# Will this change to a Trainium2 kernel pass its check?

The kernel runs 3 model parts in a row (internlm, longf, tinymoe) on the 8 cores of one Trainium2 chip. It is written with Tile and Bass and kept as a source tree under src/, which a build step joins into one file. The check builds it, runs it in the instruction-level simulator with the race detector on, and compares the outputs with a reference. The source before the change passes.

## The change

~~~diff
--- a/src/common/memory.py
+++ b/src/common/memory.py
@@ -4,7 +4,8 @@
 X_OWN = WEIGHTS2 + 23_040
 Y_ALL = X_OWN + 2560
 PARTS = Y_ALL + 8192
-BIASES = PARTS + 6144 + 1024
+FIRST = PARTS + 6144
+BIASES = FIRST + 4096
 WORK = BIASES + 1792
 WORK_END = END
 EARLY = C
--- a/src/internlm/attention.py
+++ b/src/internlm/attention.py
@@ -4,6 +4,7 @@
 from src.common.types import BF16, F32, P
 from src.internlm.config import HEAD, QUERIES, SCALE, TILES
 BANK_TILES = 4
+LATER = (0, TILES - 1)
 def score(k, plan, i, g):
     ring = k.pairs if i < BANK_TILES else k.wide
     out = ring.take("score", [P, i + 1, P], F32)
@@ -13,28 +14,29 @@
         k.nc.tensor.matmul(out[:, first:last, :], lhsT=query, rhs=keys[:, first:last, :], start=True, stop=last <= i)
     chain(k.nc, out[:, i, :], [(k.consts.ident[:], k.consts.upto[:])], start=False)
     return out
+def score_heads(k, plan, i):
+    plan.scores[i] = [score(k, plan, i, g)[:].rearrange("t j r -> t (j r)") for g in range(QUERIES)]
 def begin_weights(k, plan, i):
-    scores = [score(k, plan, i, g)[:].rearrange("t j r -> t (j r)") for g in range(QUERIES)]
     tiles = plan.weighted[i] = [plan.weights.take() for _ in range(QUERIES)]
     flat = [t[:].rearrange("t j r -> t (j r)")[:, : (i + 1) * P] for t in tiles]
     plan.scored[i] = flat, plan.small.take()[:]
-    exponents(k.nc, flat, scores, SCALE, plan.scored[i][1])
+    exponents(k.nc, flat, plan.scores[i], SCALE, plan.scored[i][1])
 def end_weights(k, plan, i):
     normalize(k.nc, *plan.scored[i])
 def weigh(k, plan, i):
+    score_heads(k, plan, i)
     begin_weights(k, plan, i)
     end_weights(k, plan, i)
-def flip_weights(k, plan, i):
+def flip_weights(k, plan, i, engines=("dve", "act")):
     count = i + 1
     turned = plan.weightsT.take()
-    turns = k.pairs if count == TILES else k.turns
-    for g, engine in enumerate(("dve", "act")):
-        bank = turns.take("turn", [P, count, P], BF16)
+    for g, engine in enumerate(engines):
+        bank = (k.flips if i in LATER else k.turns).take("turn", [P, count, P], BF16)
         flip(k.nc, bank, [plan.weighted[i][g][:, j, :] for j in range(count)], k.consts.ident)
         copy(k.nc, engine, turned[:, :count, g, :], bank[:])
     plan.weighted[i] = turned
 def mix_values(k, link, plan, i):
-    out = (k.sums if i == TILES - 1 else k.mixes).take("mix", [HEAD, QUERIES, P], F32)
+    out = (k.sums if i in LATER else k.mixes).take("mix", [HEAD, QUERIES, P], F32)
     chain(k.nc, out[:], [(plan.v[:, j, :], plan.weighted[i][:, j]) for j in range(i + 1)])
     mix = plan.mix.take()
     copy(k.nc, "act", mix[:], out[:])
--- a/src/internlm/loads.py
+++ b/src/internlm/loads.py
@@ -2,10 +2,10 @@
 from src.common.types import P
 from src.internlm.config import ANGLE_PARTS, CHUNKS, QUERIES, STEPS, TILES, WEIGHTS
 from src.internlm.tokens import far_columns, near_columns
-def projection_loads(k, plan, c):
+def projection_loads(k, plan, c, weights):
     size = STEPS // CHUNKS
-    for (name, _), tile in zip(WEIGHTS, plan.w[c]):
-        src = k.ins[f"internlm_{name}"][:, :].rearrange("(p s) n -> p s n", s=STEPS)
+    for w in weights:
+        tile, src = plan.w[c][w], k.ins[f"internlm_{WEIGHTS[w][0]}"][:, :].rearrange("(p s) n -> p s n", s=STEPS)
         yield Load(tile, tile[:], src[:, c * size : (c + 1) * size, :])
 def angle_loads(k, plan, part):
     rows = slice(ANGLE_PARTS[part][0] * P, (ANGLE_PARTS[part][-1] + 1) * P)
@@ -15,11 +15,13 @@
     x = [Load(plan.x[i], plan.x[i][:], k.ins["internlm_x"][i * P : (i + 1) * P, :]) for i in range(TILES)]
     yield Load(plan.gain_row, plan.gain_row[:], k.ins["internlm_g_a"][:].unsqueeze(0), "scalar")
     yield x[0]
-    yield from projection_loads(k, plan, 0)
+    yield from projection_loads(k, plan, 0, (1, 2))
     yield x[1]
+    yield from projection_loads(k, plan, 1, (1, 2))
     yield from angle_loads(k, plan, 0)
-    yield from projection_loads(k, plan, 1)
     yield x[2]
+    yield from projection_loads(k, plan, 0, (0,))
+    yield from projection_loads(k, plan, 1, (0,))
     yield from angle_loads(k, plan, 1)
     yield from x[3:]
 def output_loads(k, plan, core):
--- a/src/internlm/plan.py
+++ b/src/internlm/plan.py
@@ -1,5 +1,5 @@
 from src.common.arena import A, B, C, D, Ring
-from src.common.memory import GATHERED, WORK, WORK_END, X_OWN, Y_ALL
+from src.common.memory import FIRST, GATHERED, WORK, WORK_END, X_OWN, Y_ALL
 from src.common.types import BF16, CORES, F32, P
 from src.internlm.config import ANGLE_PARTS, CHUNKS, FAR_COLUMNS, HEAD, NEAR_COLUMNS, PACK, QUERIES, STEPS, TILES, TURNED, WEIGHTS, WIDTH
 class Plan:
@@ -7,13 +7,13 @@
         a = k.arena
         tiles = range(TILES)
         self.x = [a.sbuf("x", [P, WIDTH], BF16, C + 4096 * i, "load-attn1") for i in tiles]
-        size, at, self.w = STEPS // CHUNKS, C + 20_480, []
-        for c in range(CHUNKS):
-            self.w.append([])
-            for name, width in WEIGHTS:
-                self.w[c].append(a.sbuf(name, [P, size, width], BF16, at, "load-attn1"))
-                at += size * width * 2
+        s, self.w = k.area(C + 20_480, C + 36_864), [[None] * len(WEIGHTS) for _ in range(CHUNKS)]
+        for w in (1, 2, 0):
+            for c in range(CHUNKS):
+                name, width = WEIGHTS[w]
+                self.w[c][w] = s.take(name, [P, STEPS // CHUNKS, width], BF16, "load-attn1" if w else "load-attn2")
         self.xT = Ring(a, "xT", [P, STEPS, P], BF16, D, 2, "attn1")
+        self.first_xT = a.sbuf("first_xT", [P, STEPS, P], BF16, FIRST, "attn1-attn2")
         self.mix_all = [a.sbuf("mix_all", [P, CORES, QUERIES, P], BF16, GATHERED + 4096 * i, "load-proj1") for i in tiles]
         s = k.area(D + 28_672, D + 36_864)
         self.w_near = s.take("w_near", [P, CORES, QUERIES, NEAR_COLUMNS], BF16, "load-proj1")
@@ -37,6 +37,7 @@
         ]
         self.root = s.take("root", [P, TILES], F32, "load-attn1")
         self.mean_square = s.take("mean_square", [P, TILES], F32, "load-attn1")
+        self.squares = s.take("squares", [P, 2], F32, "load-attn1")
         self.raw = s.ring("raw", [P, TURNED, HEAD], BF16, 1, "attn1")
         self.qk = s.ring("qk", [P, TURNED, HEAD], BF16, 1, "attn1")
         self.part = s.ring("part", [P, 2, TURNED, HEAD], BF16, 1, "attn1")
@@ -46,7 +47,8 @@
         self.weightsT = s.ring("weightsT", [P, TILES, QUERIES, P], BF16, 1, "attn1")
         self.small = s.ring("small", [P, 4, QUERIES], F32, 4, "attn1")
         self.mix = s.ring("mix", [P, QUERIES, P], BF16, 3, "attn1")
-        self.scaled, self.flipped, self.projected, self.heads, self.scored, self.weighted = {}, {}, {}, {}, {}, {}
+        self.scaled, self.flipped, self.projected, self.raws, self.heads = {}, {}, {}, {}, {}
+        self.scores, self.scored, self.weighted = {}, {}, {}
     def angles_of(self, i):
         part = next(n for n, tiles in enumerate(ANGLE_PARTS) if i in tiles)
         return [t[:, i - ANGLE_PARTS[part][0], :] for t in self.angles[part]]
--- a/src/internlm/qkv.py
+++ b/src/internlm/qkv.py
@@ -1,37 +1,45 @@
 from src.common.evac import copy, scaled
 from src.common.pe import flip
 from src.common.types import ALU, BF16, F32, P
-from src.internlm.config import CHUNKS, HEAD, QKV, STEPS, TURNED
-def project(k, plan, i, steps):
-    if steps[0] == 0:
-        plan.projected[i] = k.heads.take("qkv", [P, QKV], F32)
-    out, xT, size = plan.projected[i], plan.flipped[i], STEPS // CHUNKS
-    for s in steps:
-        at = 0
-        for tile in plan.w[s // size]:
-            width = tile.shape[-1]
-            start, stop = (s, at) == (0, 0), s == STEPS - 1 and at + width == QKV
-            rhs = tile[:, s % size, :]
-            k.nc.tensor.matmul(out[:, at : at + width], lhsT=xT[:, s, :], rhs=rhs, start=start, stop=stop, skip_group_check=True)
-            at += width
-def turn_heads(k, plan, i):
-    nc = k.nc
-    root, qkv = plan.root[:, i : i + 1], plan.projected[i]
-    raw, part, qk = plan.raw.take(), plan.part.take(), plan.qk.take()
-    scaled(nc, "act", raw[:].rearrange("t h e -> t (h e)"), qkv[:, 0 : TURNED * HEAD], root)
-    scaled(nc, "act", plan.v[:, i, :], qkv[:, TURNED * HEAD :], root)
-    pairs, straight, crossed, out = (t.rearrange("t h (two e) -> t h two e", two=2) for t in (raw[:], part[:, 0], part[:, 1], qk[:]))
+from src.internlm.config import CHUNKS, HEAD, QKV, QUERIES, STEPS, TURNED, WEIGHTS
+QUERY, KEY = range(QUERIES), range(QUERIES, TURNED)
+SIZE = STEPS // CHUNKS
+def spot(weight):
+    at = sum(width for _, width in WEIGHTS[:weight])
+    return slice(at, at + WEIGHTS[weight][1])
+def open_bank(k, plan, i):
+    plan.projected[i] = k.heads.take("qkv", [P, QKV], F32)
+def project(k, plan, i, chunk, weights, start, stop):
+    out, xT = plan.projected[i], plan.flipped[i]
+    for n in range(SIZE):
+        for w in weights:
+            first, last = (n, w) == (0, weights[0]), (n, w) == (SIZE - 1, weights[-1])
+            rhs = plan.w[chunk][w][:, n, :]
+            lhsT = xT[:, chunk * SIZE + n, :]
+            k.nc.tensor.matmul(out[:, spot(w)], lhsT=lhsT, rhs=rhs, start=start and first, stop=stop and last, skip_group_check=True)
+def scale_heads(k, plan, i, heads=range(TURNED)):
+    some, root, qkv = slice(heads[0], heads[-1] + 1), plan.root[:, i : i + 1], plan.projected[i]
+    raw = plan.raws[i] = plan.raw.take()
+    wide = qkv[:, heads[0] * HEAD : (heads[-1] + 1) * HEAD]
+    scaled(k.nc, "act", raw[:, some].rearrange("t h e -> t (h e)"), wide, root)
+    if heads[-1] == KEY[0]:
+        scaled(k.nc, "act", plan.v[:, i, :], qkv[:, TURNED * HEAD :], root)
+def turn_heads(k, plan, i, heads=range(TURNED)):
+    nc, count, some = k.nc, len(heads), slice(heads[0], heads[-1] + 1)
+    raw, part, qk = plan.raws[i], plan.part.take(), plan.qk.take()
+    views = (raw[:, some], part[:, 0, some], part[:, 1, some], qk[:, some])
+    pairs, straight, crossed, out = (t.rearrange("t h (two e) -> t h two e", two=2) for t in views)
     cos, sin = plan.angles_of(i)
-    cos = cos.unsqueeze(1).unsqueeze(1).to_broadcast([P, TURNED, 2, HEAD // 2])
-    sin = sin.unsqueeze(1).to_broadcast([P, TURNED, HEAD // 2])
+    cos = cos.unsqueeze(1).unsqueeze(1).to_broadcast([P, count, 2, HEAD // 2])
+    sin = sin.unsqueeze(1).to_broadcast([P, count, HEAD // 2])
     nc.vector.tensor_tensor(straight, pairs, cos, ALU.mult)
     for half in range(2):
         nc.vector.tensor_tensor(crossed[:, :, half, :], pairs[:, :, 1 - half, :], sin, ALU.mult)
     for half, op in enumerate((ALU.subtract, ALU.add)):
         nc.vector.tensor_tensor(out[:, :, half, :], straight[:, :, half, :], crossed[:, :, half, :], op)
     plan.heads[i] = qk
-def flip_heads(k, plan, i):
-    bank = k.flips.take("flip", [P, TURNED, P], BF16)
-    flip(k.nc, bank, [plan.heads[i][:, h, :] for h in range(TURNED)], k.consts.ident)
-    copy(k.nc, "dve", plan.qkT[:, i], bank[:])
+def flip_heads(k, plan, i, heads=range(TURNED)):
+    bank = k.flips.take("flip", [P, len(heads), P], BF16)
+    flip(k.nc, bank, [plan.heads[i][:, h, :] for h in heads], k.consts.ident)
+    copy(k.nc, "dve", plan.qkT[:, i, heads[0] : heads[-1] + 1], bank[:])
 
--- a/src/internlm/tokens.py
+++ b/src/internlm/tokens.py
@@ -18,14 +18,21 @@
 def scale_tokens(k, plan, i):
     plan.scaled[i] = plan.xg.take()
     k.nc.vector.tensor_tensor(plan.scaled[i][:], plan.x[i][:], plan.gain[:], ALU.mult)
+def square_half(k, plan, i, half):
+    columns = slice(half * WIDTH // 2, (half + 1) * WIDTH // 2)
+    mean_square(k.nc, plan.squares[:, half : half + 1], plan.x[i][:, columns], WIDTH, plan.junk.take()[:, columns])
+def add_squares(k, plan, i, core):
+    k.nc.gpsimd.tensor_tensor(plan.mean_square[:, i : i + 1], plan.squares[:, 0:1], plan.squares[:, 1:2], ALU.add)
+    roots(k, plan, i, core)
 def statistics(k, plan, i, core):
-    one = slice(i, i + 1)
-    mean_square(k.nc, plan.mean_square[:, one], plan.x[i][:], WIDTH, plan.junk.take()[:])
-    inverse_root(k.nc, plan.root[:, one], plan.mean_square[:, one], EPS, k.consts.half[:])
+    mean_square(k.nc, plan.mean_square[:, i : i + 1], plan.x[i][:], WIDTH, plan.junk.take()[:])
+    roots(k, plan, i, core)
+def roots(k, plan, i, core):
+    inverse_root(k.nc, plan.root[:, i : i + 1], plan.mean_square[:, i : i + 1], EPS, k.consts.half[:])
     k.nc.gpsimd.tensor_copy(plan.x_near[:, i, :], plan.x[i][:, near_columns(core)])
     k.nc.gpsimd.tensor_copy(plan.x_far[:, i, :], plan.x[i][:, far_columns(core)])
 def flip_tokens(k, plan, i):
-    xT = plan.flipped[i] = plan.xT.take()
+    xT = plan.flipped[i] = plan.xT.take() if i else plan.first_xT
     blocks = plan.scaled[i][:].rearrange("t (p s) -> t s p", s=STEPS)
     for half, engine in enumerate(("dve", "act")):
         bank = k.flips.take("flip", [P, HALF, P], BF16)
--- a/src/longf/plan.py
+++ b/src/longf/plan.py
@@ -26,11 +26,11 @@
         s = k.area(WORK, WORK_END - 1760)
         self.mix = s.take("mix2", [P, TOKENS], BF16, "attn2-ffn2")
         self.mix_all = s.take("mix2_all", [P, CORES, OWN], BF16, "attn2-ffn2")
-        self.near_wide = s.ring("near_wide", [NEAR, WIDTH], BF16, 1, "crit2")
         self.scored, self.weighted, self.flipped = {}, {}, {}
     def _near(self, k):
         s = k.area(LATE, LATE + 24_576)
         self.xT = s.ring("x2T", [P, STEPS, P], BF16, 2, "attn2-crit2")
+        self.near_wide = s.ring("near_wide", [NEAR, WIDTH], BF16, 1, "crit2")
         self.near_mix = s.take("near_mix", [P, NEAR], BF16, "attn2-crit2")
         self.near_mix_all = s.take("near_mix_all", [P, CORES, NEAR], BF16, "attn2-crit2")
         self.near_mask = s.take("near_mask", [NEAR, NEAR_TILES * P], BF16, "attn2-crit2")
--- a/src/schedule.py
+++ b/src/schedule.py
@@ -9,7 +9,6 @@
 from src.internlm import output as output1
 from src.internlm import qkv as qkv1
 from src.internlm import tokens as tokens1
-from src.internlm.config import STEPS as STEPS1
 from src.internlm.config import TILES as TILES1
 from src.internlm.plan import Plan as Plan1
 from src.longf import attention as attention2
@@ -25,8 +24,7 @@
 from src.tinymoe import tokens as tokens3
 from src.tinymoe.pipeline import Pipeline
 from src.tinymoe.plan import Plan as Plan3
-QUARTER = STEPS1 // 4
-LATER_SENDS = 13
+LATER_SENDS = 14
 class Schedule:
     def __init__(self, k):
         self.k = k
@@ -46,22 +44,41 @@
     def begin(self):
         self.load(loads1.first_loads(self.k, self.one))
         self.core, self.pool_core = self.k.nc.sync.partition_id(), self.k.nc.gpsimd.partition_id()
-        self.connect([t[:] for t in self.one.mix_all[:-1] + [self.one.y_near[i] for i in (1, 2, 3)]], 2 * TILES1 - 3, spare=LATER_SENDS)
+        self.connect([t[:] for t in self.one.mix_all[1:-1] + [self.one.y_near[i] for i in (1, 2, 3)]], 2 * TILES1 - 4, spare=LATER_SENDS)
     def internlm(self):
         k, p = self.k, self.one
+        def kv(i, c):
+            if c == 0:
+                qkv1.open_bank(k, p, i)
+            qkv1.project(k, p, i, c, (1, 2), c == 0, (i, c) == (0, 1))
+        def q(i, c):
+            if (i, c) == (0, 0):
+                qkv1.open_bank(k, p, i)
+            qkv1.project(k, p, i, c, (0,), (i, c) == (0, 0), c == 1)
         return {
             "load_w_o": lambda: self.load(loads1.output_loads(k, p, self.pool_core)),
             "stats": lambda i: tokens1.statistics(k, p, i, self.pool_core),
+            "square": lambda i, half: tokens1.square_half(k, p, i, half),
+            "add_squares": lambda i: tokens1.add_squares(k, p, i, self.pool_core),
             "flip": lambda i: tokens1.flip_tokens(k, p, i),
             "spread_gain": lambda: tokens1.spread_gain(k, p),
             "scale": lambda i: tokens1.scale_tokens(k, p, i),
-            "project": lambda i, q: qkv1.project(k, p, i, range(q * QUARTER, (q + 1) * QUARTER)),
+            "kv": kv,
+            "q": q,
+            "raise_heads": lambda i: qkv1.scale_heads(k, p, i),
+            "raise_key": lambda: qkv1.scale_heads(k, p, 0, qkv1.KEY),
+            "raise_query": lambda: qkv1.scale_heads(k, p, 0, qkv1.QUERY),
             "turn": lambda i: qkv1.turn_heads(k, p, i),
+            "turn_key": lambda: qkv1.turn_heads(k, p, 0, qkv1.KEY),
+            "turn_query": lambda: qkv1.turn_heads(k, p, 0, qkv1.QUERY),
+            "flip_key": lambda: qkv1.flip_heads(k, p, 0, qkv1.KEY),
+            "flip_query": lambda: qkv1.flip_heads(k, p, 0, qkv1.QUERY),
             "flip_heads": lambda i: qkv1.flip_heads(k, p, i),
             "weigh": lambda i: attention1.weigh(k, p, i),
             "begin_weights": lambda i: attention1.begin_weights(k, p, i),
             "end_weights": lambda i: attention1.end_weights(k, p, i),
-            "flip_weights": lambda i: attention1.flip_weights(k, p, i),
+            "flip_weights": lambda i, *engines: attention1.flip_weights(k, p, i, engines or ("dve", "act")),
+            "score": lambda i: attention1.score_heads(k, p, i),
             "mix": lambda i: attention1.mix_values(k, self.link, p, i),
             "near_out": lambda i: output1.project_near(k, self.link, p, i),
             "far_out": lambda i: output1.project_far(k, p, i),
@@ -75,8 +92,8 @@
             arrivals = (p.near_mix_all, p.near_parts, p.near_out_rows, self.one.mix_all[-1], self.one.y_near[4])
             self.connect([t[:] for t in arrivals], 5, "near")
         def last_links():
-            arrivals = (p.mix_all, p.midT_all, *p.parts, self.three.parts, self.three.y_all)
-            self.connect([*(t[:] for t in arrivals), self.one.far[:, :, :]], 8, "last")
+            arrivals = (p.mix_all, p.midT_all, *p.parts, self.three.parts, self.three.y_all, self.one.mix_all[0])
+            self.connect([*(t[:] for t in arrivals), self.one.far[:, :, :]], 9, "last")
         group = attention2.near_group()
         tile = attention2.tile_group
         near_steps = (
--- a/src/score.py
+++ b/src/score.py
@@ -10,8 +10,19 @@
 spread_gain = step("spread_gain")
 scale = step("scale")
 load_w_o = step("load_w_o")
-project = step("project")
+kv = step("kv")
+q = step("q")
+raise_heads = step("raise_heads")
+raise_key = step("raise_key")
+raise_query = step("raise_query")
 turn = step("turn")
+turn_key = step("turn_key")
+turn_query = step("turn_query")
+flip_key = step("flip_key")
+flip_query = step("flip_query")
+score = step("score")
+square = step("square")
+add_squares = step("add_squares")
 flip_heads = step("flip_heads")
 weigh = step("weigh")
 flip_weights = step("flip_weights")
@@ -63,14 +74,13 @@
 load_lower = step("load_lower")
 INTERNLM = (
     spread_gain(), wake(20), scale(0), flip(0), stats(0), load_biases(), load_rows(),
-    project(0, 0), project(0, 1), scale(1), flip(1), stats(1), scale(2), project(0, 2), project(0, 3), turn(0), load_w_o(), stats(2),
-    load_heads(), project(1, 0), project(1, 1), flip(2), project(1, 2), scale(3), flip_heads(0), weigh(0), project(1, 3),
-    turn(1), stats(3),
-    project(2, 0), project(2, 1), flip_heads(1), flip_weights(0), flip(3), weigh(1), mix(0), project(2, 2), scale(4),
-    project(2, 3), turn(2), stats(4), late_consts(),
-    project(3, 0), flip_heads(2), flip_weights(1), project(3, 1), mix(1), weigh(2), flip(4), project(3, 2), project(3, 3),
-    turn(3), flip_weights(2), project(4, 0), flip_heads(3), mix(2), weigh(3), project(4, 1), project(4, 2), project(4, 3),
-    flip_weights(3), turn(4), mix(3), near_out(1), flip_heads(4), begin_weights(4), near_out(2), end_weights(4), near_out(3),
+    kv(0, 0), scale(1), flip(1), stats(1), kv(0, 1), raise_key(), turn_key(), scale(2), load_w_o(), load_heads(),
+    kv(1, 0), kv(1, 1), flip_key(), flip(2), stats(2), q(1, 0), q(1, 1), scale(3), raise_heads(1), turn(1), kv(2, 0),
+    flip(3), stats(3), kv(2, 1), flip_heads(1), q(2, 0), score(1), begin_weights(1), q(2, 1), raise_heads(2), end_weights(1), turn(2),
+    kv(3, 0), late_consts(), kv(3, 1), flip_weights(1), scale(4), q(3, 0), flip_heads(2), mix(1), q(3, 1), raise_heads(3),
+    score(2), begin_weights(2), turn(3), square(4, 0), flip(4), flip_heads(3), end_weights(2), score(3), flip_weights(2, "act", "act"),
+    begin_weights(3), kv(4, 0), mix(2), kv(4, 1), end_weights(3), flip_weights(3), square(4, 1), add_squares(4), q(4, 0), mix(3), q(4, 1),
+    raise_heads(4), turn(4), near_out(1), flip_heads(4), score(4), begin_weights(4), near_out(2), end_weights(4), near_out(3),
 )
 CROSSING = (
     links(0), near_consts(), flip2(0), project2(0), flip2(1), flip_heads2(0), project2(1), flip2(2), mark(1),
@@ -78,20 +88,20 @@
 )
 LONGF = (
     near_attend(0), mix(4), near_attend(1), near(0), warm(2), near_attend(2), near_attend(3),
-    flip_rows(), weigh2(0), mark(2), load_small(), load_lift(0, 1, after=2), load_lift(1, after=2), near_out(4),
+    flip_rows(), weigh2(0), mark(2), load_small(), load_lift(0, 1, after=2), load_lift(1, after=2), q(0, 0), q(0, 1), raise_query(), near_out(4),
     near(1), far_out(3), near(2), far_out(2), near(3), near(4), near(5), near(6),
-    weigh2(1), flip2(3), project2(3),
-    merge_gains(), near(7), near(8), mark_sent(3), load_lower(0, after=3), load_lift(2), flip_heads2(3), far_out(4), far_out(0), near_out(0),
-    load_own(),
+    turn_query(), weigh2(1), flip2(3), project2(3),
+    merge_gains(), near(7), near(8), mark_sent(3), load_lower(0, after=3), load_lift(2), flip_heads2(3), far_out(4), flip_query(), load_own(),
+    score(0), begin_weights(0),
 )
 TINYMOE = (
-    flip3(), keep3(), far_out(1), links(1), flip_weights2(0), mix2(0), weigh2(2), flip_weights2(1), lift(0, 0), mix2(1), lift(0, 1),
-    flip_weights2(2),
-    weigh2(3), mix2(2), lift(0, 2), lift(0, 3), flip_weights2(3), mix2(3), own(0), load_lower(1), load_lift(3),
-    load_lower(2), lift(1, 0), scales(), send_far(), lift(1, 1), lift(1, 2), factors(), gate(0), lift(1, 3), gate(1),
-    spread_norm(0), spread_norm(1), lower(0), lift(2, 0), lift(2, 1), own(1), lift(2, 2), lift(2, 3), own(2), mark_sent(6),
-    load_lift(4, after=6), load_lower(3), load_lower(4), gate(2), lower(1), expert(3), own_lift(0), own_lift(1), own_lift(2),
+    flip3(), keep3(), far_out(1), end_weights(0), links(1), flip_weights2(0), mix2(0), weigh2(2), flip_weights2(1), lift(0, 0), mix2(1),
+    lift(0, 1), flip_weights2(2), weigh2(3), mix2(2), flip_weights(0), lift(0, 2), lift(0, 3), flip_weights2(3), mix2(3), own(0), mix(0),
+    load_lower(1), load_lift(3),
+    load_lower(2), lift(1, 0), scales(), lift(1, 1), lift(1, 2), factors(), gate(0), lift(1, 3), gate(1),
+    spread_norm(0), spread_norm(1), far_out(0), near_out(0), send_far(), lower(0), lift(2, 0), lift(2, 1), own(1), lift(2, 2), lift(2, 3), own(2),
+    mark_sent(6), load_lift(4, after=6), load_lower(3), load_lower(4), gate(2), lower(1), expert(3), own_lift(0), own_lift(1), own_lift(2),
     own_lower(0), own_lower(1), own(3), own_lower(2), own_lower(3), own(4),
-    store_near(1, 2, 3, 4), store_far(), expert(4), own(5), lower(4), finish(0), own(6), finish(1), finish(2),
+    store_near(1, 2, 3, 4), store_far(), expert(4), lower(4), finish(0), own(5), own(6), finish(1), finish(2),
 )
 
--- a/src/tinymoe/plan.py
+++ b/src/tinymoe/plan.py
@@ -19,9 +19,9 @@
             self.up.append(a.sbuf("up", [P, STEPS, HIDDEN], BF16, lift + MATRIX, lift_life))
             self.down.append(a.sbuf("down", [P, HIDDEN_STEPS, WIDTH], BF16, lower, lower_life))
         s = k.area(WORK + 2048, WORK_END - 1760)
+        self.hT = s.take("hT", [P, STEPS, TOKENS], BF16, "moe-moe2")
         self.gated = s.ring("gated", [P, HIDDEN_STEPS, TOKENS], F32, 2, "moe-moe2")
         self.lifted = s.ring("lifted", [P, HIDDEN_STEPS, TOKENS], F32, 2, "moe-moe2")
-        self.hT = s.take("hT", [P, STEPS, TOKENS], BF16, "moe-moe2")
         self.root = s.take("root3", [P, TOKENS], F32, "moe-moe2")
         self.factor = s.take("factor", [P, EXPERTS, TOKENS], F32, "moe-moe2")
         source = SOURCE_WIDTH // P
@@ -36,7 +36,7 @@
         self.gain_raw = s.take("gain3", [P, STEPS // 2, 2], BF16, "attn2-moe2")
         self.merged = s.take("merged", [P, 2, STEPS], F32, "attn2-moe2")
         self.gates = s.take("gates", [TOKENS, EXPERTS], BF16, "attn2-moe2")
-        s = k.area(GATHERED, GATHERED + 10_240)
+        s = k.area(GATHERED + 4096, GATHERED + 12_288)
         self.parts = s.take("parts3", [TOKENS, WIDTH], BF16, "ffn2-out")
         self.y_all = s.take("y3_all", [TOKENS, WIDTH], BF16, "ffn2-out")
         self.part = a.sbuf("part3", [TOKENS, WIDTH], BF16, C, "moe2-out")
~~~

## Review

The diff moves BIASES and adds FIRST in src/common/memory.py, shifting WORK up by 3072 bytes, and places first_xT at FIRST with a life written attn1-attn2. This look, which follows from the plan.py hunk, asks where Plan of src/internlm places its work tiles, with which sizes and lives.

~~~text
$ cat -n src/internlm/plan.py | sed -n '1,62p'
1	from src.common.arena import A, B, C, D, Ring
2	from src.common.memory import GATHERED, WORK, WORK_END, X_OWN, Y_ALL
3	from src.common.types import BF16, CORES, F32, P
4	from src.internlm.config import ANGLE_PARTS, CHUNKS, FAR_COLUMNS, HEAD, NEAR_COLUMNS, PACK, QUERIES, STEPS, TILES, TURNED, WEIGHTS, WIDTH
5	class Plan:
6	    def __init__(self, k):
7	        a = k.arena
8	        tiles = range(TILES)
9	        self.x = [a.sbuf("x", [P, WIDTH], BF16, C + 4096 * i, "load-attn1") for i in tiles]
10	        size, at, self.w = STEPS // CHUNKS, C + 20_480, []
11	        for c in range(CHUNKS):
12	            self.w.append([])
13	            for name, width in WEIGHTS:
14	                self.w[c].append(a.sbuf(name, [P, size, width], BF16, at, "load-attn1"))
15	                at += size * width * 2
16	        self.xT = Ring(a, "xT", [P, STEPS, P], BF16, D, 2, "attn1")
17	        self.mix_all = [a.sbuf("mix_all", [P, CORES, QUERIES, P], BF16, GATHERED + 4096 * i, "load-proj1") for i in tiles]
18	        s = k.area(D + 28_672, D + 36_864)
19	        self.w_near = s.take("w_near", [P, CORES, QUERIES, NEAR_COLUMNS], BF16, "load-proj1")
20	        self.w_far = s.take("w_far", [P, CORES, QUERIES, FAR_COLUMNS], BF16, "load-proj1")
21	        self.y = Ring(a, "y", [P, NEAR_COLUMNS], BF16, B + 24_576, 3, "proj1-attn2")
22	        s = k.area(X_OWN, Y_ALL)
23	        self.x_near = s.take("x_near", [P, TILES, NEAR_COLUMNS], BF16, "load-proj1")
24	        self.x_far = s.take("x_far", [P, TILES, FAR_COLUMNS], BF16, "load-proj1")
25	        self.y_near = {
26	            i: a.sbuf("y_near", [P, CORES, NEAR_COLUMNS], BF16, Y_ALL + 1536 * (i - 1), "load-attn2") for i in tiles if i
27	        }
28	        self.y_far = a.sbuf("y_far", [P, PACK], BF16, Y_ALL + 6144, "load-attn2")
29	        self.far = k.nc.dram_tensor("far", [CORES, P, PACK], BF16)
30	        self.junk = Ring(a, "junk", [P, WIDTH], BF16, A + 24_576, 1, "load-attn1")
31	        self.xg = Ring(a, "xg", [P, WIDTH], BF16, A + 28_672, 2, "load-attn1")
32	        self.gain = a.sbuf("gain", [P, WIDTH], BF16, B + 25_600, "load-attn1")
33	        self.gain_row = a.sbuf("gain_row", [1, WIDTH], BF16, B + 29_696, "load")
34	        s = k.area(WORK, WORK_END)
35	        self.angles = [
36	            [s.take(name, [P, len(part), HEAD // 2], BF16, "load-attn1") for name in ("cos", "sin")] for part in ANGLE_PARTS
37	        ]
38	        self.root = s.take("root", [P, TILES], F32, "load-attn1")
39	        self.mean_square = s.take("mean_square", [P, TILES], F32, "load-attn1")
40	        self.raw = s.ring("raw", [P, TURNED, HEAD], BF16, 1, "attn1")
41	        self.qk = s.ring("qk", [P, TURNED, HEAD], BF16, 1, "attn1")
42	        self.part = s.ring("part", [P, 2, TURNED, HEAD], BF16, 1, "attn1")
43	        self.qkT = s.take("qkT", [P, TILES, TURNED, P], BF16, "attn1")
44	        self.v = s.take("v", [P, TILES, HEAD], BF16, "attn1")
45	        self.weights = s.ring("weights", [P, TILES, P], BF16, 2, "attn1")
46	        self.weightsT = s.ring("weightsT", [P, TILES, QUERIES, P], BF16, 1, "attn1")
47	        self.small = s.ring("small", [P, 4, QUERIES], F32, 4, "attn1")
48	        self.mix = s.ring("mix", [P, QUERIES, P], BF16, 3, "attn1")
49	        self.scaled, self.flipped, self.projected, self.heads, self.scored, self.weighted = {}, {}, {}, {}, {}, {}
50	    def angles_of(self, i):
51	        part = next(n for n, tiles in enumerate(ANGLE_PARTS) if i in tiles)
52	        return [t[:, i - ANGLE_PARTS[part][0], :] for t in self.angles[part]]
~~~

Lines 34-48 place the angles, root, raw, qk, part, qkT, v, weights, weightsT, small and mix in WORK to WORK_END with a life of attn1 or load-attn1, while the diff moves tile 0's query work into LONGF and TINYMOE. This look, from the import of Ring and k.area, asks what src/common/arena.py does with a life when two tiles share bytes, and where A, B, C, D lie.

~~~text
$ cat -n src/common/arena.py | sed -n '1,80p'
1	from math import prod
2	from src.common.types import BYTES
3	SLOT = 36_864
4	A, B, C, D = (n * SLOT for n in range(4))
5	SMALL = 4 * SLOT
6	END = 212_800
7	BANK = 2048
8	PHASES = ("load", "attn1", "proj1", "attn2", "crit2", "ffn2", "moe", "moe2", "out")
9	def size_of(shape, dtype):
10	    return -(-prod(shape[1:]) * BYTES[dtype] // 32) * 32
11	class Arena:
12	    def __init__(self, tc, stack):
13	        self.pool = stack.enter_context(tc.sbuf_pool(name="arena", bufs=1))
14	        self.banks = stack.enter_context(tc.psum_pool(name="banks", bufs=1))
15	        self.spots = []
16	        self.count = 0
17	    def fresh(self, name):
18	        self.count += 1
19	        return f"{name}_{self.count}"
20	    def claim(self, name, at, size, life):
21	        first, last = (PHASES.index(x) for x in (life.split("-") * 2)[:2])
22	        assert at % 32 == 0 and at + size <= END, (name, at, size)
23	        for other, lo, hi, since, until in self.spots:
24	            clash = at < hi and lo < at + size and first <= until and since <= last
25	            assert not clash, f"{name} and {other} share bytes"
26	        self.spots.append((name, at, at + size, first, last))
27	    def put(self, name, shape, dtype, at):
28	        label = self.fresh(name)
29	        return self.pool.tile(list(shape), dtype, name=label, tag=label, offset=at)
30	    def sbuf(self, name, shape, dtype, at, life):
31	        self.claim(name, at, size_of(shape, dtype), life)
32	        return self.put(name, shape, dtype, at)
33	    def psum(self, name, shape, dtype, bank):
34	        assert bank + -(-prod(shape[1:]) * BYTES[dtype] // BANK) <= 8, name
35	        label = self.fresh(name)
36	        return self.banks.tile(list(shape), dtype, name=label, tag=label, offset=bank * BANK)
37	class Area:
38	    def __init__(self, arena, start, end):
39	        self.arena, self.at, self.end = arena, start, end
40	    def _room(self, name, shape, dtype, count=1):
41	        at = self.at
42	        self.at += size_of(shape, dtype) * count
43	        assert self.at <= self.end, f"{name} ends at {self.at}, past {self.end}"
44	        return at
45	    def take(self, name, shape, dtype, life):
46	        return self.arena.sbuf(name, shape, dtype, self._room(name, shape, dtype), life)
47	    def ring(self, name, shape, dtype, count, life):
48	        return Ring(self.arena, name, shape, dtype, self._room(name, shape, dtype, count), count, life)
49	class Banks:
50	    def __init__(self, arena, banks, width=1):
51	        self.arena, self.places, self.turn = arena, banks[::width], 0
52	    def take(self, name, shape, dtype):
53	        bank = self.places[self.turn % len(self.places)]
54	        self.turn += 1
55	        return self.arena.psum(name, shape, dtype, bank)
56	class Ring:
57	    def __init__(self, arena, name, shape, dtype, at, count, life):
58	        self.arena, self.name, self.shape, self.dtype, self.at, self.count, self.turn = arena, name, list(shape), dtype, at, count, 0
59	        self.size = size_of(shape, dtype)
60	        arena.claim(name, at, self.size * count, life)
61	    def take(self):
62	        at = self.at + self.size * (self.turn % self.count)
63	        self.turn += 1
64	        return self.arena.put(self.name, self.shape, self.dtype, at)
~~~

Arena.claim at lines 20-26 compares only the declared phases and bytes at build time; A to D are 36864 bytes apart and END is 212800. So a life of attn1 used after attn1 is not seen by it. This look, from memory.py and config imports in the diff, asks for the constants that fix offsets and sizes: WORK, LATE, GATHERED, TURNED, HEAD, TILES, ANGLE_PARTS, TOKENS and HIDDEN.

~~~text
$ grep -rnE '^(WEIGHTS2|X_OWN|Y_ALL|PARTS|BIASES|WORK|WORK_END|EARLY|LATE|GATHERED|CHUNKS|STEPS|TILES|TURNED|QKV|WEIGHTS|WIDTH|HEAD|QUERIES|ANGLE_PARTS|TOKENS|HIDDEN|HIDDEN_STEPS|EXPERTS|SOURCE_WIDTH|MATRIX|NEAR|OWN|CORES|P|LIFT|LOWER)[A-Z_0-9, ]* =' src
src/tinymoe/config.py:1:TOKENS = 96
src/tinymoe/config.py:2:WIDTH = 1536
src/tinymoe/config.py:3:SOURCE_WIDTH = 768
src/tinymoe/config.py:4:EXPERTS = 5
src/tinymoe/config.py:5:HIDDEN = 512
src/tinymoe/config.py:6:STEPS = WIDTH // 128
src/tinymoe/config.py:7:HIDDEN_STEPS = HIDDEN // 128
src/tinymoe/config.py:8:OWN = TOKENS // 8
src/tinymoe/plan.py:5:MATRIX = 12_288
src/tinymoe/plan.py:6:PLACES = (
src/tinymoe/loads.py:3:PIECES = 2
src/schedule.py:29:LATER_SENDS = 13
src/internlm/config.py:1:TOKENS = 640
src/internlm/config.py:2:WIDTH = 2048
src/internlm/config.py:3:TILES = TOKENS // 128
src/internlm/config.py:6:HEAD = 128
src/internlm/config.py:7:QUERIES = 2
src/internlm/config.py:8:STEPS = WIDTH // 128
src/internlm/config.py:9:TURNED = QUERIES + 1
src/internlm/config.py:10:QKV = (QUERIES + 2) * HEAD
src/internlm/config.py:11:WEIGHTS = (("w_q", QUERIES * HEAD), ("w_k", HEAD), ("w_v", HEAD))
src/internlm/config.py:12:CHUNKS = 2
src/internlm/config.py:13:ANGLE_PARTS = (range(1), range(1, TILES))
src/internlm/config.py:15:NEAR_COLUMNS = READ // 8
src/internlm/config.py:17:PACK = TILES * FAR_COLUMNS + NEAR_COLUMNS
src/common/arena.py:8:PHASES = ("load", "attn1", "proj1", "attn2", "crit2", "ffn2", "moe", "moe2", "out")
src/common/consts.py:4:TILES = 4
src/common/consts.py:5:PAD = (TILES - 1) * ROWS
src/common/memory.py:3:WEIGHTS2 = CONSTANTS_END
src/common/memory.py:4:X_OWN = WEIGHTS2 + 23_040
src/common/memory.py:5:Y_ALL = X_OWN + 2560
src/common/memory.py:6:PARTS = Y_ALL + 8192
src/common/memory.py:7:BIASES = PARTS + 6144 + 1024
src/common/memory.py:8:WORK = BIASES + 1792
src/common/memory.py:9:WORK_END = END
src/common/memory.py:10:EARLY = C
src/common/memory.py:11:LATE = C + 12_288
src/common/memory.py:12:GATHERED = D + 8192
src/common/types.py:8:P = 128
src/common/types.py:9:CORES = 8
(55 lines in all)
~~~

The lines give PARTS, BIASES and WORK in a chain, LATE as C + 12288, GATHERED as D + 8192, and TURNED 3, HEAD 128, TILES 5. With these, the tiles of plan.py lines 35-48 span WORK + 0 to about WORK + 16320. The diff also edits src/longf/plan.py in the same area. This look asks which tiles of longf lie at WORK and at LATE, in which order and sizes.

~~~text
$ cat -n src/longf/plan.py | sed -n '1,60p'
1	from src.common.arena import D
2	from src.common.memory import BIASES, EARLY, GATHERED, LATE, PARTS, WEIGHTS2, WORK, WORK_END, X_OWN, Y_ALL
3	from src.common.types import BF16, CORES, F32, P
4	from src.longf.config import HALF, HEADS, HIDDEN_STEPS, NEAR, NEAR_OWN, NEAR_TILES, OWN, QKV, ROWS, STEPS, TILES, TOKENS, WIDTH
5	class Plan:
6	    def __init__(self, k):
7	        a = k.arena
8	        s = k.area(WEIGHTS2, X_OWN)
9	        self.w_qkv = s.take("w2_qkv", [P, STEPS, QKV], BF16, "load-attn2")
10	        self.w_o = s.take("w2_o", [P, STEPS, WIDTH], BF16, "load-ffn2")
11	        self.w_up = s.take("w2_up", [P, STEPS, HIDDEN_STEPS * P], BF16, "load-ffn2")
12	        self.w_down = s.take("w2_down", [P, HIDDEN_STEPS, WIDTH], BF16, "load-ffn2")
13	        s = k.area(BIASES, WORK)
14	        self.rows = s.take("rows", [ROWS, WIDTH], BF16, "load-ffn2")
15	        self.b_up = s.take("b_up", [HIDDEN_STEPS, P], BF16, "load-ffn2")
16	        self._attention(k)
17	        self._near(k)
18	        self._own(k)
19	    def _attention(self, k):
20	        s = k.area(EARLY, LATE)
21	        self.weights = s.ring("weights2", [P, 3, P], BF16, 4, "attn2-crit2")
22	        self.weightsT = s.ring("weights2T", [P, 3, P], BF16, 4, "attn2-crit2")
23	        self.small = s.ring("small2", [P, 4, HEADS], F32, 4, "attn2-crit2")
24	        self.qkv = s.take("qkv2", [P, TILES, QKV], BF16, "attn2-crit2")
25	        self.qkT = s.take("qk2T", [P, 2, TOKENS], BF16, "attn2-crit2")
26	        s = k.area(WORK, WORK_END - 1760)
27	        self.mix = s.take("mix2", [P, TOKENS], BF16, "attn2-ffn2")
28	        self.mix_all = s.take("mix2_all", [P, CORES, OWN], BF16, "attn2-ffn2")
29	        self.near_wide = s.ring("near_wide", [NEAR, WIDTH], BF16, 1, "crit2")
30	        self.scored, self.weighted, self.flipped = {}, {}, {}
31	    def _near(self, k):
32	        s = k.area(LATE, LATE + 24_576)
33	        self.xT = s.ring("x2T", [P, STEPS, P], BF16, 2, "attn2-crit2")
34	        self.near_mix = s.take("near_mix", [P, NEAR], BF16, "attn2-crit2")
35	        self.near_mix_all = s.take("near_mix_all", [P, CORES, NEAR], BF16, "attn2-crit2")
36	        self.near_mask = s.take("near_mask", [NEAR, NEAR_TILES * P], BF16, "attn2-crit2")
37	        self.picks = [s.take("pick", [P, NEAR], BF16, "attn2-crit2") for _ in range(2)]
38	        self.near_hidden = s.take("near_hidden", [P, HIDDEN_STEPS, NEAR], BF16, "crit2")
39	        self.near_midT = s.take("near_midT", [P, STEPS, NEAR], BF16, "crit2")
40	        self.near_parts = s.take("near_parts", [NEAR, WIDTH], BF16, "attn2-crit2")
41	        self.near_rows = s.take("near_rows", [NEAR_OWN, WIDTH], BF16, "crit2")
42	        self.near_out_rows = s.take("near_out_rows", [NEAR, WIDTH], BF16, "attn2-crit2")
43	        s = k.area(D + 1536, D + 3520)
44	        self.near_owners = s.take("near_owners", [NEAR, NEAR_OWN], BF16, "attn2-out")
45	        self.norms = s.take("norms", [P, 2, HALF], BF16, "attn2-ffn2")
46	        self.params = s.take("params", [P, 2 * STEPS + 1, 8], F32, "attn2-ffn2")
47	        s = k.area(WORK_END - 1760, WORK_END)
48	        self.scratch = s.ring("scratch2", [P, 24], F32, 2, "crit2-ffn2")
49	    def _own(self, k):
50	        s = k.area(X_OWN, Y_ALL)
51	        self.midT = s.take("mid2T", [P, STEPS, OWN], BF16, "ffn2")
52	        s = k.area(WEIGHTS2, WEIGHTS2 + 4608)
53	        self.hidden = s.take("hidden2", [P, HIDDEN_STEPS, TOKENS], BF16, "ffn2-out")
54	        self.wide = s.take("wide2", [P, HALF], BF16, "ffn2-out")
55	        self.y = s.take("y2", [P, HALF], BF16, "ffn2-out")
56	        s = k.area(WEIGHTS2 + 4608, WEIGHTS2 + 13_824)
57	        self.part = s.take("part2", [P, TILES, WIDTH], BF16, "moe")
58	        s = k.area(GATHERED + 12_288, GATHERED + 20_480)
59	        self.midT_all = s.take("mid2T_all", [P, CORES, STEPS, OWN], BF16, "attn2-ffn2")
60	        self.x_own = s.take("x2_own", [P, HALF], BF16, "attn2-ffn2")
~~~

The same chain of constants bears on the tinymoe hunk, where hT moves before gated at WORK + 2048 and parts3 moves to GATHERED + 4096. This look, from that hunk, asks which tiles tinymoe places over the WORK area, and with which lives, so that their bytes can be set against qkT, v, weights and weightsT.

~~~text
$ cat -n src/tinymoe/plan.py | sed -n '1,60p'
1	from src.common.arena import A, B, C, D
2	from src.common.memory import GATHERED, WORK, WORK_END
3	from src.common.types import BF16, F32, P
4	from src.tinymoe.config import EXPERTS, HIDDEN, HIDDEN_STEPS, SOURCE_WIDTH, STEPS, TOKENS, WIDTH
5	MATRIX = 12_288
6	PLACES = (
7	    (A, "attn1-moe", A + 2 * MATRIX, "attn2-moe"),
8	    (B, "load-moe", B + 2 * MATRIX, "crit2-moe"),
9	    (C + MATRIX, "ffn2-moe", C, "moe"),
10	    (A, "moe2", A + 2 * MATRIX, "moe2"),
11	    (B, "moe2", B + 2 * MATRIX, "moe2"),
12	)
13	class Plan:
14	    def __init__(self, k):
15	        a = k.arena
16	        self.gate, self.up, self.down = [], [], []
17	        for lift, lift_life, lower, lower_life in PLACES:
18	            self.gate.append(a.sbuf("gate", [P, STEPS, HIDDEN], BF16, lift, lift_life))
19	            self.up.append(a.sbuf("up", [P, STEPS, HIDDEN], BF16, lift + MATRIX, lift_life))
20	            self.down.append(a.sbuf("down", [P, HIDDEN_STEPS, WIDTH], BF16, lower, lower_life))
21	        s = k.area(WORK + 2048, WORK_END - 1760)
22	        self.gated = s.ring("gated", [P, HIDDEN_STEPS, TOKENS], F32, 2, "moe-moe2")
23	        self.lifted = s.ring("lifted", [P, HIDDEN_STEPS, TOKENS], F32, 2, "moe-moe2")
24	        self.hT = s.take("hT", [P, STEPS, TOKENS], BF16, "moe-moe2")
25	        self.root = s.take("root3", [P, TOKENS], F32, "moe-moe2")
26	        self.factor = s.take("factor", [P, EXPERTS, TOKENS], F32, "moe-moe2")
27	        source = SOURCE_WIDTH // P
28	        d = k.area(D + 3520, GATHERED)
29	        self.scale = d.take("scale3", [TOKENS, 1], F32, "moe")
30	        self.high = d.take("high", [TOKENS, 1], BF16, "moe")
31	        self.low = d.take("low", [TOKENS, 1], F32, "moe")
32	        self.scales = d.take("scales", [TOKENS, 2, TOKENS], BF16, "moe")
33	        self.yT = d.take("yT", [P, source, TOKENS], BF16, "moe-moe2")
34	        self.squares = d.take("squares", [P, source, TOKENS], BF16, "moe")
35	        self.hidden = k.area(D, D + 1536).ring("hidden3", [P, HIDDEN_STEPS, TOKENS], BF16, 2, "moe-moe2")
36	        self.gain_raw = s.take("gain3", [P, STEPS // 2, 2], BF16, "attn2-moe2")
37	        self.merged = s.take("merged", [P, 2, STEPS], F32, "attn2-moe2")
38	        self.gates = s.take("gates", [TOKENS, EXPERTS], BF16, "attn2-moe2")
39	        s = k.area(GATHERED, GATHERED + 10_240)
40	        self.parts = s.take("parts3", [TOKENS, WIDTH], BF16, "ffn2-out")
41	        self.y_all = s.take("y3_all", [TOKENS, WIDTH], BF16, "ffn2-out")
42	        self.part = a.sbuf("part3", [TOKENS, WIDTH], BF16, C, "moe2-out")
~~~

Sizes answer the layout: v row 0 lies at WORK + 8288 to 8544, inside lifted slot 0 at 7424 to 8960; weightsT at 12128 to 14688 covers gain3, merged and gates at 12800 to 12960. Open hazards: these bytes, y ring against down[1] at B + 24576, mid2T against x_near at X_OWN, and link counts. How does Tile order a new tile placed over an older one?

~~~text
$ grep -rnE 'overlap|offset=|released|stale|same bytes' docs
(library or docs, not printed)
~~~

The search pointed to docs/trainium-docs/programming-models/02-tile.md line 29, which names an explicit offset in a pool and a section on such offsets; that line does not yet say how overlapping tiles are ordered. This look follows that pointer and asks whether a later tile on shared bytes waits for the whole older tile or only for the touched bytes.

~~~text
$ cat -n docs/trainium-docs/programming-models/02-tile.md | sed -n '26,105p'
(library or docs, not printed)
~~~

The page answered that, with tiles placed by offset=, a tile's first write is held until older tiles that were filled on the bytes it covers have been used for the last time, so whole tiles count, not touched bytes. That sharpens two hazards: weightsT of tile 0 against gain3, merged and gates, and lifted against v. Who writes and uses gain_raw, merged, gates and lifted?

~~~text
$ grep -rnE 'gain_raw|\.merged|\.gates|\.lifted|\.gated|plan\.v\b|weightsT|\.hT\b|def (lift|gate|small_loads|load_small|factors|merge)|"(lift|gate|load_small|merge_gains|factors)"' src
src/tinymoe/tokens.py:9:def merge_gains(k, plan, before):
src/tinymoe/tokens.py:14:            gain = plan.gain_raw[:].rearrange("p s b -> p (s b)")[:, at : at + SOURCE_STEPS]
src/tinymoe/tokens.py:15:            k.nc.vector.tensor_tensor(plan.merged[:, which, at : at + SOURCE_STEPS], source, gain, ALU.mult)
src/tinymoe/tokens.py:23:        gain, bias = (plan.merged[:, which, n : n + 1] for which in range(2))
src/tinymoe/tokens.py:24:        scale_and_shift(k.nc, ("dve", "act")[n % 2], plan.hT[:, n, :], plan.banks[n % 2][:, n % SOURCE_STEPS // 2, :], gain, bias)
src/tinymoe/tokens.py:40:def factors(k, plan):
src/tinymoe/tokens.py:48:        chain(nc, factor[:, x, :], [(plan.gates[:, x : x + 1].to_broadcast([TOKENS, P]), scale) for scale in both])
src/tinymoe/experts.py:5:def lift_banks(k, count=2):
src/tinymoe/experts.py:6:    return [k.lifts.take("lift", [P, HIDDEN_STEPS, TOKENS], F32) for _ in range(count)]
src/tinymoe/experts.py:7:def lift_matrix(k, plan, w, bank, steps):
src/tinymoe/experts.py:9:        last = chain(k.nc, bank[:, f, :], [(w[:, s, f * P : (f + 1) * P], plan.hT[:, s, :]) for s in ORDER])
src/tinymoe/experts.py:11:def lift(k, plan, x, quarter, sums):
src/tinymoe/experts.py:16:def gate(k, plan, x, sums):
src/tinymoe/experts.py:18:    gated, lifted, hidden = plan.gated.take(), plan.lifted.take(), plan.hidden.take()
src/tinymoe/plan.py:18:            self.gate.append(a.sbuf("gate", [P, STEPS, HIDDEN], BF16, lift, lift_life))
src/tinymoe/plan.py:22:        self.gated = s.ring("gated", [P, HIDDEN_STEPS, TOKENS], F32, 2, "moe-moe2")
src/tinymoe/plan.py:23:        self.lifted = s.ring("lifted", [P, HIDDEN_STEPS, TOKENS], F32, 2, "moe-moe2")
src/tinymoe/plan.py:24:        self.hT = s.take("hT", [P, STEPS, TOKENS], BF16, "moe-moe2")
src/tinymoe/plan.py:36:        self.gain_raw = s.take("gain3", [P, STEPS // 2, 2], BF16, "attn2-moe2")
src/tinymoe/plan.py:37:        self.merged = s.take("merged", [P, 2, STEPS], F32, "attn2-moe2")
src/tinymoe/plan.py:38:        self.gates = s.take("gates", [TOKENS, EXPERTS], BF16, "attn2-moe2")
src/tinymoe/loads.py:4:def small_loads(k, plan):
src/tinymoe/loads.py:5:    yield Load(plan.gates, plan.gates[:], k.ins["tinymoe_gates"][:, :])
src/tinymoe/loads.py:6:    yield Load(plan.gain_raw, plan.gain_raw[:], k.ins["tinymoe_g_m"][:].rearrange("(s p b) -> p s b", p=P, b=2), "gpsimd")
src/tinymoe/loads.py:12:def lift_loads(k, plan, x, which):
src/tinymoe/loads.py:13:    for name, tile in [(("gate", plan.gate[x]), ("up", plan.up[x]))[n] for n in which]:
src/tinymoe/pipeline.py:7:        self.lifted, self.scaled, self.opened, self.closed, self.lowered = (
src/tinymoe/pipeline.py:12:        banks, gated, lifted, hidden = lift_banks(k), plan.gated.take(), plan.lifted.take(), plan.hidden.take()
src/tinymoe/pipeline.py:15:            (self.lifted, 2): list(matrices),
src/tinymoe/pipeline.py:19:            (self.lowered, 1): [plan.down[x - 1], before, *sums, plan.hT],
src/tinymoe/pipeline.py:23:                lift_matrix(k, plan, w, bank, range(HIDDEN_STEPS)).then_inc(self.lifted, 1)
src/tinymoe/pipeline.py:29:        nc.vector.wait_ge(self.lifted, 1)
src/tinymoe/pipeline.py:33:        nc.vector.wait_ge(self.lifted, 2)
src/score.py:50:load_small = step("load_small")
src/score.py:53:merge_gains = step("merge_gains")
src/score.py:56:factors = step("factors")
src/score.py:57:lift = step("lift")
src/score.py:58:gate = step("gate")
src/schedule.py:138:        def lift(x, *quarters):
src/schedule.py:141:        def gate(x):
(53 lines in all)
~~~

lifted is taken in experts.py line 18, in gate, not lift, so v is a question of score order. gates is loaded by loads.py line 5 and read in tokens.py line 48 inside factors, after mix(0). Do the new offsets fit the build's asserts in WORK, and does the kernel fix instruction order by hand?

~~~text
$ grep -rnE 'CONSTANTS_END|manual_schedule|TileContext|tile_critical|longf/config|^(TOKENS|WIDTH|HEADS?|HALF|NEAR|NEAR_OWN|NEAR_TILES|OWN|ROWS|STEPS|TILES|HIDDEN_STEPS|QKV|READ|FAR_COLUMNS) =|Banks\(' src
src/tinymoe/config.py:1:TOKENS = 96
src/tinymoe/config.py:2:WIDTH = 1536
src/tinymoe/config.py:6:STEPS = WIDTH // 128
src/tinymoe/config.py:7:HIDDEN_STEPS = HIDDEN // 128
src/tinymoe/config.py:8:OWN = TOKENS // 8
src/tinymoe/pipeline.py:21:        with k.tc.tile_critical(name=f"expert_{x}", done=done):
src/schedule.py:176:    with tc.manual_schedule():
src/internlm/tokens.py:7:HALF = STEPS // 2
src/internlm/config.py:1:TOKENS = 640
src/internlm/config.py:2:WIDTH = 2048
src/internlm/config.py:3:TILES = TOKENS // 128
src/internlm/config.py:6:HEAD = 128
src/internlm/config.py:8:STEPS = WIDTH // 128
src/internlm/config.py:10:QKV = (QUERIES + 2) * HEAD
src/internlm/config.py:14:READ = 768
src/internlm/config.py:16:FAR_COLUMNS = (WIDTH - READ) // 8
src/common/stream.py:19:            with self.tc.tile_critical(name=f"load_{self.count}", done={(sem, 16): [load.tile] for sem, load in group}):
src/common/order.py:10:        with self.tc.tile_critical(name=f"hold_{n}", done={}):
src/common/consts.py:3:ROWS = P // CORES
src/common/consts.py:4:TILES = 4
src/common/memory.py:2:from src.common.program import CONSTANTS_END
src/common/memory.py:3:WEIGHTS2 = CONSTANTS_END
src/common/program.py:5:CONSTANTS_END = SMALL + 1312
src/common/program.py:10:        self.consts = Consts(self.nc, Area(self.arena, SMALL, CONSTANTS_END))
src/common/program.py:13:        self.flips = Banks(self.arena, [0, 1])
src/common/program.py:14:        self.spread = Banks(self.arena, [2, 3, 4, 5])
src/common/program.py:15:        self.pairs = Banks(self.arena, [2, 3])
src/common/program.py:16:        self.wide = Banks(self.arena, [2, 3, 4, 5], width=2)
src/common/program.py:17:        self.turns = Banks(self.arena, [5, 4])
src/common/program.py:18:        self.mixes = Banks(self.arena, [5])
src/common/program.py:19:        self.heads = Banks(self.arena, [6, 7])
src/common/program.py:20:        self.outputs = Banks(self.arena, [7])
src/common/program.py:21:        self.far = Banks(self.arena, [6, 7])
src/common/program.py:22:        self.near = Banks(self.arena, [2, 3])
src/common/program.py:23:        self.scores = Banks(self.arena, [4, 5, 0, 1, 4, 5, 4, 5, 4, 5])
src/common/program.py:24:        self.sums = Banks(self.arena, [6, 7])
src/common/program.py:25:        self.lifts = Banks(self.arena, [2, 3, 4, 5])
src/common/program.py:26:        self.lone = Banks(self.arena, [0])
src/common/program.py:27:        self.own = Banks(self.arena, [0, 4, 5])
src/common/program.py:28:    def area(self, start=CONSTANTS_END, end=END):
(54 lines in all)
~~~

Asserts in WORK: WEIGHTS2 is 147456 + 1312 = 148768, WORK becomes 194592 and 212800 - 194592 = 18208 holds 16352. schedule.py line 176 opens manual_schedule; longf sizes were cut from that list, so LATE stays open. This look, from line 176 and the lift and gate steps at 138-141, asks in which order the scores run and what factors and load_small call.

~~~text
$ cat -n src/schedule.py | sed -n '108,187p'
108	        return {
109	            "mark": lambda n: k.marks.pass_by(k.nc.tensor, n),
110	            "mark_sent": lambda n: k.marks.pass_by(k.nc.gpsimd, n),
111	            "hold_sends": lambda n: k.marks.hold_sends(n),
112	            "late_consts": lambda: k.consts.late(),
113	            "wake": lambda n: keep_warm(k.nc, k.flips.take("warm", [P, P], F32)[:], k.consts.ident[:], n),
114	            "warm": lambda n, bank=0: keep_warm(k.nc, k.arena.psum("warm", [P, 512], F32, bank)[:], p.w_o[:, 0, 0:512], 2 * n),
115	            "near_consts": lambda: near.constants(k, p),
116	            "flip_rows": lambda: params2.flip_rows(k, p),
117	            "spread_norm": lambda n: own.spread_norm(k, p, n),
118	            "flip2": lambda j: tokens2.flip_tokens(k, p, self.one, j),
119	            "project2": lambda j: qkv2.project(k, p, j),
120	            "flip_heads2": lambda j: qkv2.flip_heads(k, p, j),
121	            "links": lambda n: (near_links, last_links)[n](),
122	            "load_heads": lambda: self.load(loads2.head_loads(k, p, self.pool_core)),
123	            "load_biases": lambda: self.load(loads2.bias_loads(k, p, self.core)),
124	            "load_rows": lambda: self.load(loads2.row_loads(k, p)),
125	            "load_own": lambda: loads2.load_own_rows(k, p, self.one),
126	            "weigh2": lambda j: attention2.weigh(k, p, tile(j)),
127	            "flip_weights2": lambda j: attention2.flip_weights(k, p, tile(j)),
128	            "mix2": lambda j: attention2.mix_values(k, p, tile(j), attention2.owned(p, j)),
129	            "near_attend": lambda n: near_attention[n](),
130	            "near": lambda n: near_steps[n](),
131	            "own": lambda n: own_steps[n](),
132	            "own_lift": lambda f: own.lift(k, p, f),
133	            "own_lower": lambda j: [own.lower(k, p, j, h) for h in range(2)],
134	        }
135	    def tinymoe(self):
136	        k, p = self.k, self.three
137	        sums, hidden = {}, {}
138	        def lift(x, *quarters):
139	            for quarter in quarters or range(4):
140	                experts3.lift(k, p, x, quarter, sums.setdefault(x, []))
141	        def gate(x):
142	            hidden[x] = experts3.gate(k, p, x, sums[x])
143	        pipeline = Pipeline(k.tc)
144	        def step(x):
145	            hidden[x] = pipeline.step(k, p, x, hidden[x - 1], self.sums)
146	        def lower(x):
147	            if x == 0:
148	                self.sums = experts3.output_banks(k)
149	            experts3.lower(k, p, x, hidden[x], self.sums)
150	        last_steps = (
151	            lambda: (output3.partial(k, p, self.sums), output3.scatter(self.link, p)),
152	            lambda: output3.finish(k, self.link, p, self.two.near_owners[:]),
153	            lambda: self.link.collect(
154	                [self.two.landed, p.landed],
155	                lambda: (own.store_output(k, self.two), output3.store(k, p)),
156	                ENGINE.SP,
157	                ENGINE.Activation,
158	            ),
159	        )
160	        return {
161	            "load_small": lambda: self.load(loads3.small_loads(k, p)),
162	            "load_lift": lambda x, *which: self.load(loads3.lift_loads(k, p, x, which or (0, 1))),
163	            "load_lower": lambda x: self.load(loads3.lower_loads(k, p, x)),
164	            "merge_gains": lambda: tokens3.merge_gains(k, p, self.two),
165	            "flip3": lambda: tokens3.flip_tokens(k, p, self.two),
166	            "keep3": lambda: tokens3.keep_tokens(k, p, self.two),
167	            "scales": lambda: tokens3.scales(k, p),
168	            "factors": lambda: tokens3.factors(k, p),
169	            "lift": lift,
170	            "gate": gate,
171	            "lower": lower,
172	            "expert": step,
173	            "finish": lambda n: last_steps[n](),
174	        }
175	def run(tc, ins, outs, stack):
176	    with tc.manual_schedule():
177	        s = Schedule(Program(tc, ins, outs, stack))
178	        s.begin()
179	        for steps in (score.INTERNLM, score.CROSSING, score.LONGF, score.TINYMOE):
180	            s.play(steps)
181	        s.links.close()
~~~

The longf hunk moves near_wide into the LATE area, whose tiles must stay below w_q at C + 28672. This look asks for the sizes in src/longf/config.py, imported at line 4 of longf/plan.py.

~~~text
$ cat -n src/longf/config.py | sed -n '1,30p'
1	TOKENS = 512
2	WIDTH = 768
3	TILES = TOKENS // 128
4	HEAD = 64
5	HEADS = 2
6	WORKERS = 6
7	STEPS = WIDTH // 128
8	QKV = 3 * HEADS * HEAD
9	HIDDEN = 3072
10	HIDDEN_STEPS = HIDDEN // 8 // 128
11	OWN = TOKENS // 8
12	ROWS_A_TILE = OWN // TILES
13	HALF = WIDTH // 2
14	SCALE = 0.125
15	EPS = 1e-5
16	WINDOW = 128
17	FIRST_TILE = 1
18	NEAR = 96
19	NEAR_TILES = 3
20	NEAR_OWN = NEAR // 8
21	NORMS = ("g_a", "b_a", "g_m", "b_m")
22	ROW_QKV, ROW_O, ROW_DOWN, ROW_NORMS = 0, 1, 2, 3
23	ROWS = ROW_NORMS + len(NORMS)
~~~

gates is loaded at loads.py line 5, and tokens.py line 48 uses it in a chain under factors. The decisive hazard is weightsT of tile 0 against that use, so this look asks which lines of src/tinymoe/tokens.py read gain_raw, merged and gates, on which engine, and whether any copy frees gates before mix(0).

~~~text
$ cat -n src/tinymoe/tokens.py | sed -n '1,60p'
1	from src.common.norms import scale_and_shift
2	from src.common.pe import chain, flip
3	from src.common.types import ALU, BF16, F32, FN, P
4	from src.longf.config import NORMS, ROW_NORMS
5	from src.longf.params import norm_of, pair_columns
6	from src.tinymoe.config import EPS, EXPERTS, SOURCE_WIDTH, STEPS, TOKENS
7	SOURCE_STEPS = SOURCE_WIDTH // P
8	ORDER = [n + at for n in range(SOURCE_STEPS) for at in range(0, STEPS, SOURCE_STEPS)]
9	def merge_gains(k, plan, before):
10	    for which in range(2):
11	        row = ROW_NORMS + NORMS.index(("g_m", "b_m")[which])
12	        source = before.params[:, SOURCE_STEPS : 2 * SOURCE_STEPS, row]
13	        for at in range(0, STEPS, SOURCE_STEPS):
14	            gain = plan.gain_raw[:].rearrange("p s b -> p (s b)")[:, at : at + SOURCE_STEPS]
15	            k.nc.vector.tensor_tensor(plan.merged[:, which, at : at + SOURCE_STEPS], source, gain, ALU.mult)
16	def flip_tokens(k, plan, before):
17	    plan.banks = []
18	    for b in range(2):
19	        bank = k.flips.take("flip", [P, SOURCE_STEPS // 2, TOKENS], BF16)
20	        flip(k.nc, bank, [before.near_out_rows[:, pair_columns(n)] for n in range(b, SOURCE_STEPS, 2)], k.consts.ident)
21	        plan.banks.append(bank)
22	    for n in ORDER:
23	        gain, bias = (plan.merged[:, which, n : n + 1] for which in range(2))
24	        scale_and_shift(k.nc, ("dve", "act")[n % 2], plan.hT[:, n, :], plan.banks[n % 2][:, n % SOURCE_STEPS // 2, :], gain, bias)
25	def keep_tokens(k, plan, before):
26	    for n in range(SOURCE_STEPS):
27	        gain, bias = norm_of(before, "m", n, pairs=True)
28	        scale_and_shift(k.nc, ("dve", "act")[n % 2], plan.yT[:, n, :], plan.banks[n % 2][:, n // 2, :], gain, bias)
29	def scales(k, plan):
30	    nc = k.nc
31	    nc.scalar.activation(plan.squares[:], plan.yT[:], FN.Square)
32	    total = k.sums.take("squares", [TOKENS, 1], F32)
33	    chain(nc, total[:], [(plan.squares[:, n, :], k.consts.one[:]) for n in range(SOURCE_STEPS)])
34	    nc.vector.tensor_scalar(plan.scale[:], total[:], scalar1=1.0 / SOURCE_WIDTH, scalar2=EPS, op0=ALU.mult, op1=ALU.add)
35	    nc.gpsimd.tensor_tensor(plan.scale[:], plan.scale[:], k.consts.half[:TOKENS, :], ALU.pow)
36	    nc.vector.tensor_copy(plan.high[:], plan.scale[:])
37	    nc.vector.tensor_tensor(plan.low[:], plan.scale[:], plan.high[:], ALU.subtract)
38	    for n, part in enumerate((plan.high, plan.low)):
39	        nc.vector.tensor_scalar_mul(plan.scales[:, n, :], k.consts.ident[:TOKENS, :TOKENS], part[:])
40	def factors(k, plan):
41	    nc = k.nc
42	    both = [plan.scales[:, n, :] for n in range(2)]
43	    root = k.sums.take("root", [P, TOKENS], F32)
44	    chain(nc, root[:], [(k.consts.one[:TOKENS, :].to_broadcast([TOKENS, P]), scale) for scale in both])
45	    nc.vector.tensor_copy(plan.root[:], root[:])
46	    factor = k.sums.take("factor", [P, EXPERTS, TOKENS], F32)
47	    for x in range(EXPERTS):
48	        chain(nc, factor[:, x, :], [(plan.gates[:, x : x + 1].to_broadcast([TOKENS, P]), scale) for scale in both])
49	    nc.vector.tensor_copy(plan.factor[:], factor[:])
~~~

config.py of longf gives WIDTH 768, NEAR 96 and TOKENS 512, and tokens.py line 48 reads gates in factors, so LATE fits, and gates lives past mix(0). schedule.py lines 176-180 play the scores in order under manual_schedule. Left open: y ring against down[1], mid2T against x_near, and link counts. Does the changed kernel get through the build?

## Verdict

1. The change moves tile 0's queries, weights, flip and mix into LONGF and TINYMOE, while plan.py still places weightsT with a life of attn1. Arena.claim (arena.py 20-26) compares declared lives, so it stays silent.
2. Offsets from WORK: angles 1280, root, mean_square and squares 96, raw 768, qk 768, part 1536, qkT 3840, v 1280, weights 2560, so weightsT covers 12128-14688. In tinymoe 2048 + hT 2304 + gated 3072 + lifted 3072 + root3 384 + factor 1920 puts gain3 at 12800, merged at 12832, gates at 12928-12960.
3. Before, weightsT was finished before load_small. Now load_small in LONGF writes gates (loads.py 5), and flip_weights(0) in TINYMOE takes weightsT anew.
4. By 02-tile.md, its first write waits for the last use of gates, even though tile 0 fills 512 bytes.
5. gates is read by the chain in factors (tokens.py 48), placed after mix(0) in the score; manual_schedule (schedule.py 176), opened without engines=, keeps that order on each engine. mix(0), also a chain, needs weightsT. So weightsT waits for factors, which stands behind mix(0): a cycle.
6. Closed: lifted is taken in gate (experts.py 18), after mix(0) last reads v; LATE tiles sum to 13824, below w_q at 16384; WORK fits 18208.
7. Open, unread: down[1] under the y ring, mid2T over x_near, and link counts. The cycle weighs most.

Forecast: deadlock.

## The check

~~~text
tile_stack_internlm_longf_tinymoe.py: 40 modules, 1567 lines
E   concourse.bass_interp.DeadlockException: Deadlock detected!
E   Tile weightsT_303_2770 (needed by I-2776, InstTensorCopy from src/common/evac.py:4) is waiting for a slot of tag 'weightsT_303' (without tag= or offset=, a tile's tag is its name) of pool 'arena' (bufs=1); live tiles on the bytes of that tag's free slots: gates_103_215.
E   Tile flip_307_2826 (needed by I-2827, InstMatmult from src/common/pe.py:10) is waiting for a slot of tag 'flip_307' (without tag= or offset=, a tile's tag is its name) of pool 'banks' (bufs=1); live tiles on the bytes of that tag's free slots: turn_304_2771.
E   If tiles on the same bytes must be live at the same time, give one of them other bytes, for example with offset= or a larger ring window.
Core 0 deadlocked waiting for tile slot weightsT_303_2770 (space=SB, bytes=327680, tag=Some("weightsT_303_arena_97")) in I-2776
Core 0 deadlocked waiting for tile slot weightsT_303_2770 (space=SB, bytes=327680, tag=Some("weightsT_303_arena_97")) in I-2773
Core 0 deadlocked waiting for tile slot flip_307_2826 (space=PSUM, bytes=262144, tag=Some("flip_307_banks_100")) in I-2827
(cores stuck: [0]; every core's waits and its program are in check.log)
1 failed
~~~

## Finding the cause

The build stopped as traced: weightsT_303 waits for gates, and a later flip waits for the turn bank. gain3 and merged are not named, in line with tokens.py lines 15 and 24 being played earlier, so gates needs bytes outside 12128 to 14688. Which areas and offsets does src/ claim near WORK_END - 1760?

~~~text
$ grep -rnE 'WORK_END|\bEND\b|FIRST\b|\.area\(' src
src/tinymoe/plan.py:2:from src.common.memory import GATHERED, WORK, WORK_END
src/tinymoe/plan.py:21:        s = k.area(WORK + 2048, WORK_END - 1760)
src/tinymoe/plan.py:28:        d = k.area(D + 3520, GATHERED)
src/tinymoe/plan.py:35:        self.hidden = k.area(D, D + 1536).ring("hidden3", [P, HIDDEN_STEPS, TOKENS], BF16, 2, "moe-moe2")
src/tinymoe/plan.py:39:        s = k.area(GATHERED + 4096, GATHERED + 12_288)
src/internlm/plan.py:2:from src.common.memory import FIRST, GATHERED, WORK, WORK_END, X_OWN, Y_ALL
src/internlm/plan.py:10:        s, self.w = k.area(C + 20_480, C + 36_864), [[None] * len(WEIGHTS) for _ in range(CHUNKS)]
src/internlm/plan.py:16:        self.first_xT = a.sbuf("first_xT", [P, STEPS, P], BF16, FIRST, "attn1-attn2")
src/internlm/plan.py:18:        s = k.area(D + 28_672, D + 36_864)
src/internlm/plan.py:22:        s = k.area(X_OWN, Y_ALL)
src/internlm/plan.py:34:        s = k.area(WORK, WORK_END)
src/common/arena.py:6:END = 212_800
src/common/arena.py:22:        assert at % 32 == 0 and at + size <= END, (name, at, size)
src/common/memory.py:1:from src.common.arena import C, D, END
src/common/memory.py:7:FIRST = PARTS + 6144
src/common/memory.py:8:BIASES = FIRST + 4096
src/common/memory.py:10:WORK_END = END
src/common/program.py:1:from src.common.arena import END, SMALL, Area, Arena, Banks
src/common/program.py:28:    def area(self, start=CONSTANTS_END, end=END):
src/longf/plan.py:2:from src.common.memory import BIASES, EARLY, GATHERED, LATE, PARTS, WEIGHTS2, WORK, WORK_END, X_OWN, Y_ALL
src/longf/plan.py:8:        s = k.area(WEIGHTS2, X_OWN)
src/longf/plan.py:13:        s = k.area(BIASES, WORK)
src/longf/plan.py:20:        s = k.area(EARLY, LATE)
src/longf/plan.py:26:        s = k.area(WORK, WORK_END - 1760)
src/longf/plan.py:31:        s = k.area(LATE, LATE + 24_576)
src/longf/plan.py:43:        s = k.area(D + 1536, D + 3520)
src/longf/plan.py:47:        s = k.area(WORK_END - 1760, WORK_END)
src/longf/plan.py:50:        s = k.area(X_OWN, Y_ALL)
src/longf/plan.py:52:        s = k.area(WEIGHTS2, WEIGHTS2 + 4608)
src/longf/plan.py:56:        s = k.area(WEIGHTS2 + 4608, WEIGHTS2 + 13_824)
src/longf/plan.py:58:        s = k.area(GATHERED + 12_288, GATHERED + 20_480)
src/longf/plan.py:61:        s = k.area(PARTS, BIASES)
~~~

The message covers the build cycle alone, and the y ring against down[1] and mid2T against x_near stayed open from plan.py line 21 and lines 22-23 of internlm. This look asks which lines take y, x_near, x_far, midT and mix_all, so that a second cycle behind the first can be ruled in or out.

~~~text
$ grep -rnE '\.y\.take|x_near|x_far|\.midT\b|mix_all\b|y_far|\.far\b' src
src/schedule.py:47:        self.connect([t[:] for t in self.one.mix_all[1:-1] + [self.one.y_near[i] for i in (1, 2, 3)]], 2 * TILES1 - 4, spare=LATER_SENDS)
src/schedule.py:92:            arrivals = (p.near_mix_all, p.near_parts, p.near_out_rows, self.one.mix_all[-1], self.one.y_near[4])
src/schedule.py:95:            arrivals = (p.mix_all, p.midT_all, *p.parts, self.three.parts, self.three.y_all, self.one.mix_all[0])
src/schedule.py:96:            self.connect([*(t[:] for t in arrivals), self.one.far[:, :, :]], 9, "last")
src/internlm/tokens.py:32:    k.nc.gpsimd.tensor_copy(plan.x_near[:, i, :], plan.x[i][:, near_columns(core)])
src/internlm/tokens.py:33:    k.nc.gpsimd.tensor_copy(plan.x_far[:, i, :], plan.x[i][:, far_columns(core)])
src/internlm/output.py:8:    heads = [(plan.mix_all[i][:, r, g, :], w[:, r, g, :]) for r in range(CORES) for g in range(QUERIES)]
src/internlm/output.py:12:    return plan.y_far[:, i * FAR_COLUMNS : (i + 1) * FAR_COLUMNS]
src/internlm/output.py:14:    return plan.y_far[:, TILES * FAR_COLUMNS :]
src/internlm/output.py:16:    out = project_columns(k, k.outputs, plan, i, plan.w_near, plan.x_near[:, i, :])
src/internlm/output.py:20:    y = plan.y.take()
src/internlm/output.py:24:    out = project_columns(k, k.far, plan, i, plan.w_far, plan.x_far[:, i, :])
src/internlm/output.py:27:    plan.landed = link.to_first([plan.far[:, :, :]], [(lambda rank: plan.far[rank, :, :], plan.y_far[:])])
src/internlm/output.py:35:    out, far = k.outs[0], plan.far[1:, :, :].rearrange("r p c -> p r c")
src/internlm/output.py:39:        own = plan.y_far[:, 0 : TILES * FAR_COLUMNS].rearrange("p (i c) -> p i c", i=TILES)
src/internlm/plan.py:17:        self.mix_all = [a.sbuf("mix_all", [P, CORES, QUERIES, P], BF16, GATHERED + 4096 * i, "load-proj1") for i in tiles]
src/internlm/plan.py:23:        self.x_near = s.take("x_near", [P, TILES, NEAR_COLUMNS], BF16, "load-proj1")
src/internlm/plan.py:24:        self.x_far = s.take("x_far", [P, TILES, FAR_COLUMNS], BF16, "load-proj1")
src/internlm/plan.py:28:        self.y_far = a.sbuf("y_far", [P, PACK], BF16, Y_ALL + 6144, "load-attn2")
src/internlm/plan.py:29:        self.far = k.nc.dram_tensor("far", [CORES, P, PACK], BF16)
src/internlm/attention.py:43:    link.gather(plan.mix_all[i][:], mix[:], "R e g t -> S e R g t")
src/common/program.py:21:        self.far = Banks(self.arena, [6, 7])
src/longf/near.py:30:    wide_chain(k, plan.near_out, [(plan.near_mix_all[:, r, :], plan.w_o[:, r, :]) for r in range(WORKERS)], False, True)
src/longf/plan.py:28:        self.mix_all = s.take("mix2_all", [P, CORES, OWN], BF16, "attn2-ffn2")
src/longf/plan.py:35:        self.near_mix_all = s.take("near_mix_all", [P, CORES, NEAR], BF16, "attn2-crit2")
src/longf/plan.py:51:        self.midT = s.take("mid2T", [P, STEPS, OWN], BF16, "ffn2")
src/longf/own.py:27:    pairs = [(k.consts.row(ROW_O, ROWS, OWN), plan.rows[:]), *((plan.mix_all[:, r, :], plan.w_o[:, r, :]) for r in range(WORKERS))]
src/longf/own.py:39:        scale_and_shift(k.nc, ("dve", "act")[h], plan.midT[:, s, :], bank[:, b, h * OWN : (h + 1) * OWN], gain, bias)
src/longf/own.py:40:    link.gather(plan.midT_all[:], plan.midT[:], "R p s t -> S p R s t")
src/longf/own.py:66:            pair = (plan.midT[:, h * BLOCKS + b, :], k.consts.ident[:])
src/longf/attention.py:61:    link.gather(plan.near_mix_all[:], plan.near_mix[:], "R e t -> S e R t")
src/longf/attention.py:63:    link.scatter(plan.mix_all[:], plan.mix[:], "R e (S t) -> S e R t")
~~~

The grep for areas showed longf/plan.py line 47 starting at WORK_END - 1760; the last grep showed mid2T written at own.py line 39, and output.py line 20 taking y. How do the near steps stand in schedule.py?

~~~text
$ cat -n src/schedule.py | sed -n '28,107p'
28	class Schedule:
29	    def __init__(self, k):
30	        self.k = k
31	        self.one, self.two, self.three = Plan1(k), Plan2(k), Plan3(k)
32	        self.links = ExitStack()
33	        self.link = self.mark = None
34	        self.steps = self.internlm() | self.longf() | self.tinymoe()
35	    def connect(self, outs, sends, stream=None, spare=0):
36	        self.links.close()
37	        self.link = self.links.enter_context(exchange(self.k.tc, outs, sends, stream, spare))
38	    def play(self, steps):
39	        for step in steps:
40	            self.mark = step.after
41	            self.steps[step.name](*step.numbers)
42	    def load(self, loads):
43	        self.k.stream.load(loads, self.mark)
44	    def begin(self):
45	        self.load(loads1.first_loads(self.k, self.one))
46	        self.core, self.pool_core = self.k.nc.sync.partition_id(), self.k.nc.gpsimd.partition_id()
47	        self.connect([t[:] for t in self.one.mix_all[1:-1] + [self.one.y_near[i] for i in (1, 2, 3)]], 2 * TILES1 - 4, spare=LATER_SENDS)
48	    def internlm(self):
49	        k, p = self.k, self.one
50	        def kv(i, c):
51	            if c == 0:
52	                qkv1.open_bank(k, p, i)
53	            qkv1.project(k, p, i, c, (1, 2), c == 0, (i, c) == (0, 1))
54	        def q(i, c):
55	            if (i, c) == (0, 0):
56	                qkv1.open_bank(k, p, i)
57	            qkv1.project(k, p, i, c, (0,), (i, c) == (0, 0), c == 1)
58	        return {
59	            "load_w_o": lambda: self.load(loads1.output_loads(k, p, self.pool_core)),
60	            "stats": lambda i: tokens1.statistics(k, p, i, self.pool_core),
61	            "square": lambda i, half: tokens1.square_half(k, p, i, half),
62	            "add_squares": lambda i: tokens1.add_squares(k, p, i, self.pool_core),
63	            "flip": lambda i: tokens1.flip_tokens(k, p, i),
64	            "spread_gain": lambda: tokens1.spread_gain(k, p),
65	            "scale": lambda i: tokens1.scale_tokens(k, p, i),
66	            "kv": kv,
67	            "q": q,
68	            "raise_heads": lambda i: qkv1.scale_heads(k, p, i),
69	            "raise_key": lambda: qkv1.scale_heads(k, p, 0, qkv1.KEY),
70	            "raise_query": lambda: qkv1.scale_heads(k, p, 0, qkv1.QUERY),
71	            "turn": lambda i: qkv1.turn_heads(k, p, i),
72	            "turn_key": lambda: qkv1.turn_heads(k, p, 0, qkv1.KEY),
73	            "turn_query": lambda: qkv1.turn_heads(k, p, 0, qkv1.QUERY),
74	            "flip_key": lambda: qkv1.flip_heads(k, p, 0, qkv1.KEY),
75	            "flip_query": lambda: qkv1.flip_heads(k, p, 0, qkv1.QUERY),
76	            "flip_heads": lambda i: qkv1.flip_heads(k, p, i),
77	            "weigh": lambda i: attention1.weigh(k, p, i),
78	            "begin_weights": lambda i: attention1.begin_weights(k, p, i),
79	            "end_weights": lambda i: attention1.end_weights(k, p, i),
80	            "flip_weights": lambda i, *engines: attention1.flip_weights(k, p, i, engines or ("dve", "act")),
81	            "score": lambda i: attention1.score_heads(k, p, i),
82	            "mix": lambda i: attention1.mix_values(k, self.link, p, i),
83	            "near_out": lambda i: output1.project_near(k, self.link, p, i),
84	            "far_out": lambda i: output1.project_far(k, p, i),
85	            "send_far": lambda: output1.send_far(self.link, p),
86	            "store_near": lambda *tiles: output1.store_near(k, p, tiles),
87	            "store_far": lambda: output1.store_far(k, self.link, p),
88	        }
89	    def longf(self):
90	        k, p = self.k, self.two
91	        def near_links():
92	            arrivals = (p.near_mix_all, p.near_parts, p.near_out_rows, self.one.mix_all[-1], self.one.y_near[4])
93	            self.connect([t[:] for t in arrivals], 5, "near")
94	        def last_links():
95	            arrivals = (p.mix_all, p.midT_all, *p.parts, self.three.parts, self.three.y_all, self.one.mix_all[0])
96	            self.connect([*(t[:] for t in arrivals), self.one.far[:, :, :]], 9, "last")
97	        group = attention2.near_group()
98	        tile = attention2.tile_group
99	        near_steps = (
100	            lambda: near.begin_projection(k, p, self.one),
101	            lambda: near.end_projection(k, p),
102	            lambda: near.norm_mid(k, p),
103	            lambda: near.flip_mid(k, p),
104	            lambda: near.lift(k, p),
105	            lambda: near.begin_lower(k, p),
106	            lambda: near.lower(k, self.link, p),
107	            lambda: near.sum_parts(k, p),
~~~

The mid2T hazard turns on whether own.py line 39 runs before near_out(0) reads x_near of tile 0. This look asks in which function of src/longf/own.py mid2T is filled.

~~~text
$ cat -n src/longf/own.py | sed -n '14,75p'
14	    ROWS,
15	    ROWS_A_TILE,
16	    STEPS,
17	    TILES,
18	    TOKENS,
19	    WORKERS,
20	)
21	from src.longf.params import norm_of, up_bias
22	BLOCKS = HALF // P
23	LAST = ("g_m", "b_m")
24	def project(k, plan):
25	    out = k.lone.take("out2", [P, HALF], F32)
26	    k.nc.tensor.matmul(out[:], lhsT=k.consts.ident[:], rhs=plan.x_own[:], start=True, stop=False, skip_group_check=True)
27	    pairs = [(k.consts.row(ROW_O, ROWS, OWN), plan.rows[:]), *((plan.mix_all[:, r, :], plan.w_o[:, r, :]) for r in range(WORKERS))]
28	    for n, (lhsT, w) in enumerate(pairs):
29	        for h in range(2):
30	            columns, last = w[:, h * HALF : (h + 1) * HALF], n == len(pairs) - 1
31	            k.nc.tensor.matmul(out[h * OWN : (h + 1) * OWN, :], lhsT=lhsT, rhs=columns, start=False, stop=last, skip_group_check=True)
32	    standardize_pairs(k.nc, plan.wide[:], out[:], EPS, plan.scratch.take(), k.consts.half[:])
33	def gather_mid(k, link, plan):
34	    bank = k.lone.take("flip", [P, BLOCKS, P], BF16)
35	    flip(k.nc, bank, cut(plan.wide[:]), k.consts.ident)
36	    for s in range(STEPS):
37	        h, b = divmod(s, BLOCKS)
38	        gain, bias = norm_of(plan, "a", s)
39	        scale_and_shift(k.nc, ("dve", "act")[h], plan.midT[:, s, :], bank[:, b, h * OWN : (h + 1) * OWN], gain, bias)
40	    link.gather(plan.midT_all[:], plan.midT[:], "R p s t -> S p R s t")
41	def spread_norm(k, plan, n):
42	    out = k.sums.take("spread", [P, HALF], F32)
43	    for h in range(2):
44	        row = k.consts.row(ROW_NORMS + NORMS.index(LAST[n]), ROWS, OWN)
45	        chain(k.nc, out[h * OWN : (h + 1) * OWN, :], [(row, plan.rows[:, h * HALF : (h + 1) * HALF])])
46	    copy(k.nc, "act", plan.norms[:, n, :], out[:])
47	def lift(k, plan, f):
48	    bank = k.own.take("hidden2", [P, TOKENS], F32)
49	    chain(k.nc, bank[:], [(plan.w_up[:, s, f * P : (f + 1) * P], plan.midT_all[:, :, s, :]) for s in range(STEPS)])
50	    out = plan.hidden[:, f, :].rearrange("p (j r t) -> p r j t", j=TILES, r=CORES)
51	    tokens = bank[:].rearrange("p (r j t) -> p r j t", j=TILES, r=CORES)
52	    k.nc.scalar.activation(out, tokens, FN.Gelu_apprx_tanh, bias=up_bias(plan, f))
53	def lower(k, plan, j, h):
54	    bank = k.own.take("down2", [P, HALF], F32)
55	    tokens, columns = slice(j * P, (j + 1) * P), slice(h * HALF, (h + 1) * HALF)
56	    chain(k.nc, bank[:], [(plan.hidden[:, f, tokens], plan.w_down[:, f, columns]) for f in range(HIDDEN_STEPS)])
57	    copy(k.nc, ("act", "dve")[h], plan.part[:, j, columns], bank[:])
58	def scatter_parts(link, plan, n):
59	    tiles = slice(2 * n, 2 * n + 2)
60	    link.scatter(plan.parts[n][:], plan.part[:, tiles, :], "R (S t) j c -> S (R t) j c", t=ROWS_A_TILE)
61	def finish(k, plan):
62	    bank = k.lone.take("rows", [P, HALF], F32)
63	    for h in range(2):
64	        rows, columns = bank[h * OWN : (h + 1) * OWN, :], slice(h * HALF, (h + 1) * HALF)
65	        for b in range(BLOCKS):
66	            pair = (plan.midT[:, h * BLOCKS + b, :], k.consts.ident[:])
67	            k.nc.tensor.matmul(rows[:, b * P : (b + 1) * P], lhsT=pair[0], rhs=pair[1], start=b == 0, stop=False, skip_group_check=True)
68	        parts = [(k.consts.owners(j), plan.parts[j // 2][:, j % 2, columns]) for j in range(TILES)]
69	        pairs = [(k.consts.row(ROW_DOWN, ROWS, OWN), plan.rows[:, columns]), *parts]
70	        for n, (lhsT, rhs) in enumerate(pairs):
71	            k.nc.tensor.matmul(rows, lhsT=lhsT, rhs=rhs, start=False, stop=n == len(pairs) - 1, skip_group_check=True)
72	    standardize_pairs(k.nc, plan.wide[:], bank[:], EPS, plan.scratch.take(), k.consts.half[:])
73	    for out, op, n in ((plan.wide, ALU.mult, 0), (plan.y, ALU.add, 1)):
74	        k.nc.vector.tensor_tensor(out[:], plan.wide[:], plan.norms[:, n, :], op)
75	def send(link, plan):
~~~

The grep named output.py line 20 as the taker of y and line 16 as a reader of x_near. The y ring lies at B + 24576 inside down[1], so this look asks whether near_out(0) reaches line 20 for tile 0.

~~~text
$ cat -n src/internlm/output.py | sed -n '1,45p'
1	from src.common.evac import copy
2	from src.common.first import on_first
3	from src.common.pe import chain
4	from src.common.types import CORES, ENGINE, F32, P
5	from src.internlm.config import FAR_COLUMNS, NEAR_COLUMNS, QUERIES, READ, TILES
6	def project_columns(k, banks, plan, i, w, x):
7	    out = banks.take("proj", [P, x.shape[-1]], F32)
8	    heads = [(plan.mix_all[i][:, r, g, :], w[:, r, g, :]) for r in range(CORES) for g in range(QUERIES)]
9	    chain(k.nc, out[:], [(k.consts.ident[:], x), *heads])
10	    return out
11	def own_far(plan, i):
12	    return plan.y_far[:, i * FAR_COLUMNS : (i + 1) * FAR_COLUMNS]
13	def own_first(plan):
14	    return plan.y_far[:, TILES * FAR_COLUMNS :]
15	def project_near(k, link, plan, i):
16	    out = project_columns(k, k.outputs, plan, i, plan.w_near, plan.x_near[:, i, :])
17	    if i == 0:
18	        copy(k.nc, "act", own_first(plan), out[:])
19	        return
20	    y = plan.y.take()
21	    copy(k.nc, "dve", y[:], out[:])
22	    link.gather(plan.y_near[i][:], y[:], "R t c -> S t R c")
23	def project_far(k, plan, i):
24	    out = project_columns(k, k.far, plan, i, plan.w_far, plan.x_far[:, i, :])
25	    copy(k.nc, "act", own_far(plan, i), out[:])
26	def send_far(link, plan):
27	    plan.landed = link.to_first([plan.far[:, :, :]], [(lambda rank: plan.far[rank, :, :], plan.y_far[:])])
28	def store_near(k, plan, tiles):
29	    def store():
30	        for i in tiles:
31	            rows = k.outs[0][i * P : (i + 1) * P, 0:READ]
32	            k.nc.sync.dma_start(out=rows, in_=plan.y_near[i][:].rearrange("t r c -> t (r c)"))
33	    on_first(k.tc, store)
34	def store_far(k, link, plan):
35	    out, far = k.outs[0], plan.far[1:, :, :].rearrange("r p c -> p r c")
36	    def others(rows, first, width):
37	        return rows[:, first + width : first + CORES * width].rearrange("t (r c) -> t r c", c=width)
38	    def store():
39	        own = plan.y_far[:, 0 : TILES * FAR_COLUMNS].rearrange("p (i c) -> p i c", i=TILES)
40	        k.nc.sync.dma_start(out=out[:, READ : READ + FAR_COLUMNS].rearrange("(i p) c -> p i c", p=P), in_=own)
41	        k.nc.sync.dma_start(out=out[0:P, 0:NEAR_COLUMNS], in_=own_first(plan))
42	        for i in range(TILES):
43	            rows = others(out[i * P : (i + 1) * P, :], READ, FAR_COLUMNS)
44	            k.nc.sync.dma_start(out=rows, in_=far[:, :, i * FAR_COLUMNS : (i + 1) * FAR_COLUMNS])
45	        k.nc.sync.dma_start(out=others(out[0:P, :], 0, NEAR_COLUMNS), in_=far[:, :, TILES * FAR_COLUMNS :])
~~~

output.py lines 17-19 return before y is taken for tile 0, so near_out(0) puts no y on the bytes of down[1]; own.py line 39 fills mid2T in gather_mid, whose place in the own steps was not printed, likely own(2), after near_out(0). Three areas reach over the bytes from WORK + 16352 to WORK_END - 1760, but their tiles end at or below WORK + 16352. Does moving gates there remove the cycle?

The message names weightsT_303, which the copy I-2776 at evac.py line 4 is to write, with gates_103 live on its bytes. weightsT covers WORK + 12128 to 14688 (internlm/plan.py), gates WORK + 12928 to 12960 (tinymoe/plan.py line 38). load_small in LONGF writes gates; its reader is factors (tinymoe/tokens.py line 48). The change to src/score.py puts flip_weights(0) and mix(0) in TINYMOE, between that load and factors. mix(0) on the tensor engine needs weightsT, weightsT needs the end of gates, and the matmuls of factors stand behind mix(0), so the order closes into a cycle. The later flip bank waits for turn_304, whose reader is the first of the two copies into weightsT, I-2773, blocked on the same slot. Before the change tile 0's weightsT was finished before load_small.

~~~diff
--- a/src/tinymoe/plan.py
+++ b/src/tinymoe/plan.py
@@ -35,7 +35,7 @@
         self.hidden = k.area(D, D + 1536).ring("hidden3", [P, HIDDEN_STEPS, TOKENS], BF16, 2, "moe-moe2")
         self.gain_raw = s.take("gain3", [P, STEPS // 2, 2], BF16, "attn2-moe2")
         self.merged = s.take("merged", [P, 2, STEPS], F32, "attn2-moe2")
-        self.gates = s.take("gates", [TOKENS, EXPERTS], BF16, "attn2-moe2")
+        self.gates = a.sbuf("gates", [TOKENS, EXPERTS], BF16, WORK_END - 1792, "attn2-moe2")
         s = k.area(GATHERED + 4096, GATHERED + 12_288)
         self.parts = s.take("parts3", [TOKENS, WIDTH], BF16, "ffn2-out")
         self.y_all = s.take("y3_all", [TOKENS, WIDTH], BF16, "ffn2-out")
~~~

With gates at WORK + 16416 to 16448, above the mix ring's end at WORK + 16352 and below scratch2, weightsT of tile 0 waits for nothing later in the order. The build likely goes through and the check likely passes; the link counts were not read and remain the main doubt.

~~~text
tile_stack_internlm_longf_tinymoe.py: 40 modules, 1567 lines
Relative error of output 0 in the simulator: 3.709e-03
Relative error of output 1 in the simulator: 6.801e-03
Relative error of output 2 in the simulator: 7.680e-03
1 passed
~~~

## Why

load_small in LONGF loads gates; TINYMOE then plays flip_weights(0), mix(0) and factors, which reads gates. gates lay inside the bytes of weightsT. By 02-tile.md, the first write to a tile placed with offset= is held until older tiles filled on the bytes it covers have had their last use. So the copies into weightsT waited for gates, whose read in factors stood behind mix(0), which needed weightsT. The build reported that deadlock: weightsT_303 waiting, gates_103 live on its bytes. Moving only gates to WORK_END - 1792 passed, which isolates the shared bytes; no run restored the old order alone. In these runs the build failed when tile 0's weightsT shared bytes with gates and was to be filled between load_small and factors; the check passed with weightsT done before load_small, or gates on other bytes.

Read before the verdict: src/internlm/plan.py:1-62, src/common/arena.py:1-80, src/longf/plan.py:1-60, src/tinymoe/plan.py:1-60, docs/trainium-docs/programming-models/02-tile.md:26-105, src/schedule.py:108-187, src/longf/config.py:1-30, src/tinymoe/tokens.py:1-60.
